# Will this change to a Trainium2 kernel pass its check?

The kernel runs 3 model parts in a row (siglip, confl, internlm) on the 8 cores of one Trainium2 chip. It is written with Tile and Bass and kept as a source tree under src/, which a build step joins into one file. The check builds it, runs it in the instruction-level simulator with the race detector on, and compares the outputs with a reference. The source before the change passes.

## The change

~~~diff
--- a/src/confl/last.py
+++ b/src/confl/last.py
@@ -77,10 +77,12 @@
         self.n = e.cf.send[i].shape[2] // 64
         self.bank = [(0 if i % 2 else 5) + j for j in range(self.n)]
         self.todo = [(j, k) for j in range(self.n) for k in range(4)]
-    def deal(self, count=None):
+    def deal(self, count=None, hidden=()):
         e, s = self.e, self.e.cf
         for j, k in self.todo[:count]:
             m = 3 * self.i + j
+            if hidden and j == 0:
+                e.nc.tensor.wait_ge(*hidden[k])
             op = e.nc.tensor.matmul(e.A.f32(self.bank[j], N), lhsT=s.f2down[:, k, m * 128 : (m + 1) * 128], rhs=s.hid[k][:, 0:N], start=k == 0, stop=k == 3)
             if k == 3:
                 self.full.append(self.pe(op))
@@ -106,21 +108,18 @@
     rs = s.rall[:].rearrange("p r t -> p (r t)")[:, 0:N]
     done = {}
     with e.tc.tile_critical(done=done):
+        ac(table(e, AF.Sqrt))
+        done[ac.at()] = aps(e.c.scrap)
         for m in range(4):
             ps = A.f32(m, N)
             nc.vector.wait_ge(pe.sem, pe(up(e, m, 1, A.f32(m, OTHERS, 64), slice(0, OTHERS))))
-            nc.scalar.wait_ge(dv.sem, dv(nc.vector.tensor_tensor(ps, ps, rs, OP.mult)))
-            ac(nc.scalar.activation(s.hid[m][:, 0:N], ps, AF.Silu, bias=bias(e, m)))
-            done[ac.at()] = aps(s.hid[m]) + banks(e, m)
-        done[ac.at()] += aps(s.cols2)
+            dv(nc.vector.tensor_tensor(ps, ps, rs, OP.mult))
         done[dv.at()] = aps(s.rall) + banks(e, 0, 1, 2, 3)
         done[pe.at()] = aps(s.f2up, s.hall1) + banks(e, 0, 1, 2, 3)
-        ac(table(e, AF.Sqrt))
-        done[ac.at()] = aps(e.c.scrap)
 def norm_ahead(e):
     nc, s, A, c = e.nc, e.cf, e.A, e.c
     pe, dv, ac = counts(e, "pe", "dv", "ac")
-    total, mean, var = A.f32(4, K, N16), A.f32(3, N16), A.f32(4, 144)[:, 128:144]
+    total, mean, var = A.f32(4, K, N16), A.f32(7, N16), A.f32(4, 144)[:, 128:144]
     rs = c.rs[:, 0:N16]
     done = {}
     with e.tc.tile_critical(done=done):
@@ -147,18 +146,22 @@
             op = nc.tensor.matmul(var, lhsT=c.ones_b[:], rhs=s.sqz[:, k, :], start=k == 0, stop=k == K - 1)
         nc.scalar.wait_ge(pe.sem, pe(op))
         nc.vector.wait_ge(ac.sem, ac(nc.scalar.activation(rs, var, AF.Sqrt, bias=c.eps[:, 1:2], scale=1.0 / D)))
+        ac(table(e, AF.Silu))
+        hidden = []
+        for m in range(4):
+            hidden.append((ac.sem, ac(nc.scalar.activation(s.hid[m][:, 0:N], A.f32(m, N), AF.Silu, bias=bias(e, m)))))
         for piece in pieces:
-            piece.deal()
+            piece.deal(hidden=hidden)
         nc.vector.wait_ge(dv.sem, dv(nc.vector.reciprocal(rs, rs)))
         nc.vector.wait_ge(dv.sem, scaled)
         nc.vector.wait_ge(dv.sem, dv(nc.vector.tensor_tensor(s.cgz[:], s.cgz[:], over(rs, K, N16), OP.mult)))
         dv(nc.vector.tensor_tensor(s.yz[:], s.cgz[:], spread(vec(s, "b_out"), N16), OP.add))
         done[dv.at()] = aps(s.yz)
-        done[ac.at()] = aps(s.cenz, s.sqz, c.rs, c.eps) + banks(e, 4)
+        done[ac.at()] = aps(s.cenz, s.sqz, c.rs, c.eps, c.scrap, s.cols2, *s.hid) + banks(e, 0, 1, 2, 3, 4)
         pieces[0].empty(dv, ac, (1,))
         pieces[1].empty(dv, ac, (0, 2))
         done[pe.at()] = aps(s.f2down, *s.hid, s.xmz, s.sqz, c.ident_b, c.ones_b) + banks(e, *range(8))
-        done[dv.at()] = pieces[0].used() + pieces[1].used() + aps(s.xz, s.cenz, s.cgz, c.rs, s.cols) + banks(e, 3, 4)
+        done[dv.at()] = pieces[0].used() + pieces[1].used() + aps(s.xz, s.cenz, s.cgz, c.rs, s.cols) + banks(e, 4)
         done[ac.at()] = pieces[0].used() + pieces[1].used()
     e.X.gather(s.zall[:], s.yz[:].rearrange("p m t -> p (m t)"), hold=True)
     for piece in pieces:
--- a/src/schedule.py
+++ b/src/schedule.py
@@ -27,7 +27,7 @@
     cf_load.vectors(e)
     il_load.vectors(e)
     cf_load.diagonals(e, range(0, 2))
-    e.stream.sent(e.sg.h0, e.sg.h1)
+    e.stream.sent(e.sg.h0)
     cf_load.weights_qkv(e)
     cf_load.weights_ffn1(e, "down")
     cache.load_keys(e, range(4, 8))
@@ -40,7 +40,7 @@
     cf_ffn.norm_first(e)
     cf_load.diagonals(e, range(2, 5))
     cache.turn_keys(e, range(0, 4), by_act=True, fill=2)
-    e.stream.sent(e.cf.h0, e.cf.h1, e.c.rs)
+    e.stream.sent(e.cf.h0)
     cf_load.weights_out(e)
     il_load.angles(e)
     cache.load_keys(e, range(8, 9))
@@ -54,7 +54,7 @@
     sg_ffn.send(e)
     cache.turn_keys(e, range(7, 9), by_act=True, fill=4)
     cf_load.diagonals(e, range(5, 8))
-    e.stream.sent(e.cf.h0, e.cf.h1)
+    e.stream.sent(e.cf.h0)
     cf_load.weights_pw1(e, 0)
     cf_load.weights_pw1(e, 1)
     cache.load_keys(e, range(9, 12))
@@ -77,28 +77,29 @@
     conv.finish(e)
     cf_ffn.norm_second(e)
     cf_ffn.residuals(e)
-    e.stream.came(e.cf.rall)
+    e.stream.sent(e.cf.h0)
+    cache.load_values(e, range(0, 1))
     sg_ffn.store(e)
     cache.turn_keys(e, (13, 12, 15, 14))
-    il_qkv.merge(e, range(5))
+    il_qkv.merge(e, range(6))
     keep_warm(e, 5, 1)
     last.ahead(e)
     last.ahead_down(e)
-    il_qkv.merge(e, range(5, 8))
+    il_qkv.merge(e, range(6, 8))
     e.stream.sent(e.cf.sendz)
-    cache.load_values(e, range(0, 1))
+    cache.load_values(e, range(1, 2))
     last.others(e)
     last.norm_ahead(e)
     e.stream.sent(e.cf.yz)
-    cache.load_values(e, range(1, 2))
+    cache.load_values(e, range(2, 3))
+    e.stream.sent(e.cf.send1)
+    cache.load_values(e, range(3, 4))
+    il_load.weights_out(e, 0)
+    il_load.weights_out(e, 1)
     il_attn.clear(e)
     keep_warm(e, 7, 0, e.il.w[7:])
 def internlm(e):
     il_qkv.qkv(e, last.Piece)
-    e.stream.sent(e.cf.send2)
-    cache.load_values(e, range(2, 4))
-    il_load.weights_out(e, 0)
-    il_load.weights_out(e, 1)
     il_attn.scores(e, lambda: last.sums(e))
     il_attn.mix(e, last.Norm)
     keep_warm(e, 2, 5)
~~~

## Review

The change moves the Silu activations of last.others into last.norm_ahead, moves the mean from bank 3 to bank 7, and reorders stream gates and value loads. This look opens src/confl/last.py around the hunks: which engine reads and writes each bank and which semaphore counts order those accesses?

~~~text
$ cat -n src/confl/last.py | sed -n '60,139p'
60	        done[pe.at()] = aps(s.f2down, *s.hidz) + banks(e, 5, 6)
61	        out = s.sendz[:].rearrange("p c (m a j) -> p m a c j", m=8, a=2)
62	        for i in range(2):
63	            src = A.f32(5 + i, 4, 2, 8, 8)
64	            engine, count, copy = ((nc.vector, dv, nc.vector.tensor_copy), (nc.scalar, ac, nc.scalar.copy))[i]
65	            engine.wait_ge(pe.sem, pe.n - 1 + i)
66	            for a in range(2):
67	                op = copy(out[:, 4 * i : 4 * i + 4, a], src[:, :, a])
68	            count(op)
69	            done[count.at()] = aps(s.sendz)
70	            count.behind(engine)
71	            done[count.at()] = banks(e, 5 + i)
72	    e.X.scatter(s.recvz[:], s.sendz[:])
73	    nc.gpsimd.tensor_copy(s.xbz[:].rearrange("p m (a j) -> p a m j", a=2), s.recvx[:, OTHERS:8, :].rearrange("p a (m j) -> p a m j", m=K))
74	class Piece:
75	    def __init__(self, e, i, pe):
76	        self.e, self.i, self.pe, self.full = e, i, pe, []
77	        self.n = e.cf.send[i].shape[2] // 64
78	        self.bank = [(0 if i % 2 else 5) + j for j in range(self.n)]
79	        self.todo = [(j, k) for j in range(self.n) for k in range(4)]
80	    def deal(self, count=None):
81	        e, s = self.e, self.e.cf
82	        for j, k in self.todo[:count]:
83	            m = 3 * self.i + j
84	            op = e.nc.tensor.matmul(e.A.f32(self.bank[j], N), lhsT=s.f2down[:, k, m * 128 : (m + 1) * 128], rhs=s.hid[k][:, 0:N], start=k == 0, stop=k == 3)
85	            if k == 3:
86	                self.full.append(self.pe(op))
87	        self.todo = self.todo[count:] if count else []
88	    def empty(self, dv, ac, by_dve):
89	        nc, e, piece = self.e.nc, self.e, self.e.cf.send[self.i]
90	        for j, bank in enumerate(self.bank):
91	            dst, src = piece[:, 0:OTHERS, j * 64 : (j + 1) * 64], e.A.f32(bank, OTHERS, 64)
92	            if j in by_dve:
93	                nc.vector.wait_ge(self.pe.sem, self.full[j])
94	                dv(nc.vector.tensor_copy(dst, src))
95	            else:
96	                nc.scalar.wait_ge(self.pe.sem, self.full[j])
97	                ac(nc.scalar.copy(dst, src))
98	    def used(self):
99	        return aps(self.e.cf.send[self.i]) + banks(self.e, *self.bank)
100	    def scatter(self):
101	        self.e.X.claim(f"recv{self.i}")
102	        self.e.X.scatter(self.e.cf.recv[self.i][:], self.e.cf.send[self.i][:])
103	def others(e):
104	    nc, s, A = e.nc, e.cf, e.A
105	    pe, dv, ac = counts(e, "pe", "dv", "ac")
106	    rs = s.rall[:].rearrange("p r t -> p (r t)")[:, 0:N]
107	    done = {}
108	    with e.tc.tile_critical(done=done):
109	        for m in range(4):
110	            ps = A.f32(m, N)
111	            nc.vector.wait_ge(pe.sem, pe(up(e, m, 1, A.f32(m, OTHERS, 64), slice(0, OTHERS))))
112	            nc.scalar.wait_ge(dv.sem, dv(nc.vector.tensor_tensor(ps, ps, rs, OP.mult)))
113	            ac(nc.scalar.activation(s.hid[m][:, 0:N], ps, AF.Silu, bias=bias(e, m)))
114	            done[ac.at()] = aps(s.hid[m]) + banks(e, m)
115	        done[ac.at()] += aps(s.cols2)
116	        done[dv.at()] = aps(s.rall) + banks(e, 0, 1, 2, 3)
117	        done[pe.at()] = aps(s.f2up, s.hall1) + banks(e, 0, 1, 2, 3)
118	        ac(table(e, AF.Sqrt))
119	        done[ac.at()] = aps(e.c.scrap)
120	def norm_ahead(e):
121	    nc, s, A, c = e.nc, e.cf, e.A, e.c
122	    pe, dv, ac = counts(e, "pe", "dv", "ac")
123	    total, mean, var = A.f32(4, K, N16), A.f32(3, N16), A.f32(4, 144)[:, 128:144]
124	    rs = c.rs[:, 0:N16]
125	    done = {}
126	    with e.tc.tile_critical(done=done):
127	        pieces = [Piece(e, i, pe) for i in range(2)]
128	        for r in range(8):
129	            op = nc.tensor.matmul(A.f32(4, 128), lhsT=c.ident_b[:], rhs=s.recvz[:, r, :], start=r == 0, stop=r == 7)
130	        nc.vector.wait_ge(pe.sem, pe(op))
131	        xm = dv(nc.vector.scalar_tensor_tensor(s.xmz[:], total, 0.5, s.xbz[:], op0=OP.mult, op1=OP.add))
132	        dv(nc.vector.scalar_tensor_tensor(s.xz[:], total, 0.5, s.xbz[:], op0=OP.mult, op1=OP.add))
133	        done[pe.at()] = aps(s.recvz)
134	        done[dv.at()] = aps(s.xbz, s.xmz)
135	        nc.tensor.wait_ge(dv.sem, xm)
136	        for k in range(K):
137	            op = nc.tensor.matmul(mean, lhsT=c.ones_b[:], rhs=s.xmz[:, k, :], start=k == 0, stop=k == K - 1)
138	        nc.vector.wait_ge(pe.sem, pe(op))
139	        nc.vector.wait_ge(dv.sem, dv.n)
~~~

Bank 3 and bank 4 are read in norm_ahead, and Piece gives piece 0 the banks from 5 and piece 1 the banks from 0, so the mean at bank 7 may meet piece 0. From that hunk, this look reads the rest of norm_ahead: what is awaited between the mean's readers and the matmuls of deal?

~~~text
$ cat -n src/confl/last.py | sed -n '138,215p'
138	        nc.vector.wait_ge(pe.sem, pe(op))
139	        nc.vector.wait_ge(dv.sem, dv.n)
140	        cen = dv(nc.vector.scalar_tensor_tensor(s.cenz[:], over(mean, K, N16), -1.0 / D, s.xz[:], op0=OP.mult, op1=OP.add))
141	        nc.scalar.wait_ge(dv.sem, cen)
142	        squared = ac(nc.scalar.activation(s.sqz[:], s.cenz[:], AF.Square))
143	        nc.vector.wait_ge(dv.sem, cen)
144	        scaled = dv(nc.vector.tensor_tensor(s.cgz[:], s.cenz[:], spread(vec(s, "g_out"), N16), OP.mult))
145	        nc.tensor.wait_ge(ac.sem, squared)
146	        for k in range(K):
147	            op = nc.tensor.matmul(var, lhsT=c.ones_b[:], rhs=s.sqz[:, k, :], start=k == 0, stop=k == K - 1)
148	        nc.scalar.wait_ge(pe.sem, pe(op))
149	        nc.vector.wait_ge(ac.sem, ac(nc.scalar.activation(rs, var, AF.Sqrt, bias=c.eps[:, 1:2], scale=1.0 / D)))
150	        for piece in pieces:
151	            piece.deal()
152	        nc.vector.wait_ge(dv.sem, dv(nc.vector.reciprocal(rs, rs)))
153	        nc.vector.wait_ge(dv.sem, scaled)
154	        nc.vector.wait_ge(dv.sem, dv(nc.vector.tensor_tensor(s.cgz[:], s.cgz[:], over(rs, K, N16), OP.mult)))
155	        dv(nc.vector.tensor_tensor(s.yz[:], s.cgz[:], spread(vec(s, "b_out"), N16), OP.add))
156	        done[dv.at()] = aps(s.yz)
157	        done[ac.at()] = aps(s.cenz, s.sqz, c.rs, c.eps) + banks(e, 4)
158	        pieces[0].empty(dv, ac, (1,))
159	        pieces[1].empty(dv, ac, (0, 2))
160	        done[pe.at()] = aps(s.f2down, *s.hid, s.xmz, s.sqz, c.ident_b, c.ones_b) + banks(e, *range(8))
161	        done[dv.at()] = pieces[0].used() + pieces[1].used() + aps(s.xz, s.cenz, s.cgz, c.rs, s.cols) + banks(e, 3, 4)
162	        done[ac.at()] = pieces[0].used() + pieces[1].used()
163	    e.X.gather(s.zall[:], s.yz[:].rearrange("p m t -> p (m t)"), hold=True)
164	    for piece in pieces:
165	        piece.scatter()
166	def sums(e):
167	    return f.sums(e, e.cf.recv[0:2], SUMS[0:2])
168	class Norm:
169	    def __init__(self, e, pe, dv, ac):
170	        self.e, self.pe, self.dv, self.ac = e, pe, dv, ac
171	        s = e.cf
172	        self.cen, self.cb, self.sq, self.rs = s.cen[:, :, 0:W], s.cb, s.sq[:, :, 0:W], e.c.rs[:, 0:W]
173	        self.mean, self.var = e.A.f32(7, W), e.A.f32(4, W)
174	        self.halves = ((0, 4), (4, 8))
175	    def total(self):
176	        s = self.e.cf
177	        op, _ = f.sums(self.e, s.recv[2:], SUMS[2:])
178	        self.e.nc.vector.wait_ge(self.pe.sem, self.pe(op))
179	        self.added = f.added(self.e, self.dv, s.recv, SUMS, 0.5, s.xb, [s.xm, s.xf])
180	    def center(self):
181	        nc, s, pe, dv, ac = self.e.nc, self.e.cf, self.pe, self.dv, self.ac
182	        nc.tensor.wait_ge(dv.sem, self.added[0])
183	        nc.vector.wait_ge(dv.sem, self.added[1])
184	        for k in range(K):
185	            op = nc.tensor.matmul(self.mean, lhsT=self.e.c.ones_b[:], rhs=s.xm[:, k, :], start=k == 0, stop=k == K - 1)
186	        nc.vector.wait_ge(pe.sem, pe(op))
187	        self.squares = []
188	        for a, b in self.halves:
189	            at = dv(nc.vector.scalar_tensor_tensor(self.cen[:, a:b, :], over(self.mean, 4, W), -1.0 / D, s.xf[:, a:b, :], op0=OP.mult, op1=OP.add))
190	            nc.scalar.wait_ge(dv.sem, at)
191	            self.squares.append(ac(nc.scalar.activation(self.sq[:, a:b, :], self.cen[:, a:b, :], AF.Square)))
192	    def variance(self):
193	        nc, pe, dv, ac = self.e.nc, self.pe, self.dv, self.ac
194	        for (a, b), at in zip(self.halves, self.squares):
195	            nc.tensor.wait_ge(ac.sem, at)
196	            for k in range(a, b):
197	                op = nc.tensor.matmul(self.var, lhsT=self.e.c.ones_b[:], rhs=self.sq[:, k, :], start=k == 0, stop=k == K - 1)
198	        nc.scalar.wait_ge(pe.sem, pe(op))
199	        nc.vector.wait_ge(ac.sem, ac(nc.scalar.activation(self.rs, self.var, AF.Sqrt, bias=self.e.c.eps[:, 1:2], scale=1.0 / D)))
200	        nc.vector.wait_ge(dv.sem, dv(nc.vector.reciprocal(self.rs, self.rs)))
201	        self.scaled = [dv(nc.vector.tensor_tensor(self.cb[:, a:b, :], self.cen[:, a:b, :], over(self.rs, 4, W), OP.mult)) for a, b in self.halves]
202	    def out(self, half):
203	        nc, s, dv, ac = self.e.nc, self.e.cf, self.dv, self.ac
204	        g, b = vec(s, "g_out"), vec(s, "b_out")
205	        for engine in (nc.vector, nc.scalar):
206	            engine.wait_ge(dv.sem, self.scaled[half])
207	        for k in range(4 * half, 4 * half + 4):
208	            o, x, gain, add = s.yT[:, k, :], self.cb[:, k, :], g[:, k : k + 1], b[:, k : k + 1]
209	            if k % 4 < 2:
210	                dv(nc.vector.tensor_scalar(o, x, gain, add, op0=OP.mult, op1=OP.add))
211	            else:
212	                ac(nc.scalar.activation(o, x, AF.Identity, bias=add, scale=gain))
213	    def used(self):
214	        s, c = self.e.cf, self.e.c
215	        return {
~~~

The reader of the mean feeds sqz, which the tensor engine awaits at line 145 before deal, so bank 7 closes within norm_ahead. Among the hazards that remain: the stream gates that changed, and value loads landing in memory still in use. From the schedule hunk, this look lists the definitions: where are sent, came and load_values?

~~~text
$ grep -rnE 'def (sent|came|load_values|table|counts|aps|banks|up|spot|at|behind|tile_critical|bias|merge|keep_warm|weights_out|weights_ffn1|clear)\b|stream\.(came|sent)|Stream\(' src
src/main.py:23:        self.stream = Stream(tc)
src/schedule.py:20:    e.stream.sent(e.sg.mixs)
src/schedule.py:30:    e.stream.sent(e.sg.h0, e.sg.h1)
src/schedule.py:43:    e.stream.sent(e.cf.h0, e.cf.h1, e.c.rs)
src/schedule.py:57:    e.stream.sent(e.cf.h0, e.cf.h1)
src/schedule.py:69:    e.stream.sent(e.cf.mixs)
src/schedule.py:80:    e.stream.came(e.cf.rall)
src/schedule.py:88:    e.stream.sent(e.cf.sendz)
src/schedule.py:92:    e.stream.sent(e.cf.yz)
src/schedule.py:98:    e.stream.sent(e.cf.send2)
src/internlm/attn.py:49:def clear(e):
src/internlm/cache.py:32:def load_values(e, chunks):
src/internlm/load.py:13:def weights_out(e, half):
src/internlm/qkv.py:4:def merge(e, ks):
src/common/stream.py:21:    def sent(self, *tiles):
src/common/stream.py:24:    def came(self, *tiles):
src/common/order.py:20:    def at(self, n=None):
src/common/order.py:22:    def behind(self, engine):
src/common/order.py:25:def counts(e, *names):
src/common/order.py:27:def table(e, func):
src/common/order.py:34:def keep_warm(e, bank, n, ahead=()):
src/common/order.py:42:def aps(*tensors):
src/common/order.py:44:def banks(e, *numbers):
src/common/ffn.py:6:def up(e, halls, rs, K, w, width, bias, func, hid, used):
src/common/exchange.py:11:    def sent(self, every, mine):
src/confl/last.py:12:def up(e, m, half, out, blocks):
src/confl/last.py:19:def bias(e, m):
src/confl/conv.py:8:def bias(e):
src/confl/load.py:47:def weights_ffn1(e, part):
src/confl/load.py:52:def weights_out(e):
src/siglip/ffn.py:13:def bias(e):
src/siglip/ffn.py:34:def up(e):
~~~

The grep put the stream's gates in src/common/stream.py lines 21 and 24 and the counters in src/common/order.py. From there, this look reads the stream: what does a gate wait on, and on which engine?

~~~text
$ cat -n src/common/stream.py | sed -n '1,60p'
1	RINGS = {"sync": 16, "scalar": 2, "gpsimd": 4}
2	class Stream:
3	    def __init__(self, tc):
4	        self.tc, self.turn = tc, dict.fromkeys(RINGS, 0)
5	        self.ring = {q: [tc.alloc_semaphore(f"load_{q}{i}") for i in range(n)] for q, n in RINGS.items()}
6	    def load(self, tile, parts, queue="sync"):
7	        sem = self.ring[queue][self.turn[queue] % RINGS[queue]]
8	        self.turn[queue] += 1
9	        with self.tc.tile_critical(done={(sem, 16 * len(parts)): [tile[:]]}):
10	            for out, src in parts:
11	                getattr(self.tc.nc, queue).dma_start(out=out, in_=src).then_inc(sem, 16)
12	    def whole(self, *items, queue="sync"):
13	        for tile, src in items:
14	            self.load(tile, [(tile[:], src)], queue)
15	    def rows(self, rows, parts):
16	        at, items = 0, []
17	        for vec, n, w in parts:
18	            items.append((rows[at : at + n, 0:w], vec.rearrange("(a b) -> a b", b=w)))
19	            at += n
20	        self.load(rows, items)
21	    def sent(self, *tiles):
22	        sync = self.tc.nc.sync
23	        sync.clobber_nop([sync.lower_ap(t[:]) for t in tiles])
24	    def came(self, *tiles):
25	        sync = self.tc.nc.sync
26	        sync.keepalive_nop([sync.lower_ap(t[:]) for t in tiles])
27	def blocks(ap):
28	    return ap.rearrange("(k p) f -> p k f", p=128)
~~~

The same grep put load_values in src/internlm/cache.py at line 32. This look, also from the schedule hunk, reads that file: which tile does each value chunk write, and is it loaded directly to its final place or through a staging tile?

~~~text
$ cat -n src/internlm/cache.py | sed -n '1,60p'
1	from src.common.order import aps, banks, busy, sems
2	CHUNKS, RUN, GROUP = 16, 8, 4
3	def load_keys(e, chunks):
4	    past = e.ins["internlm_k_past"].rearrange("b o s e -> (b o s) e")
5	    for c in chunks:
6	        e.stream.whole((e.il.KT[c], past[c * 1024 : c * 1024 + 1024, :].rearrange("(p j) e -> p j e", j=RUN)))
7	def turn_keys(e, chunks, by_act=False, fill=0):
8	    nc, A = e.nc, e.A
9	    pe, dv, ac = sems(e, "pe", "dv", "ac")
10	    for c in chunks:
11	        kt, bank = e.il.KT[c], 6 + c % 2
12	        on_act = by_act or c % 2
13	        who = ac if on_act else dv
14	        done = {(pe, 1): aps(e.c.ident_b) + banks(e, bank), (who, 1): [kt[:], *banks(e, bank)]}
15	        if fill:
16	            done[(pe, 2)] = aps(e.c.ones_b) + banks(e, 5)
17	        with e.tc.tile_critical(done=done):
18	            ps = A.bf(bank, 8, 128)
19	            for j in range(RUN):
20	                op = nc.tensor.transpose(ps[:, j, :], kt[:, j, :], e.c.ident_b[:])
21	            op.then_inc(pe, 1)
22	            if fill:
23	                busy(e, 5, fill).then_inc(pe, 1)
24	            dst = kt[:].rearrange("p b (j a) -> p j b a", j=RUN)
25	            src = ps.rearrange("p j (b a) -> p j b a", b=8)
26	            if on_act:
27	                nc.scalar.wait_ge(pe, 1)
28	                nc.scalar.copy(dst, src).then_inc(ac, 1)
29	            else:
30	                nc.vector.wait_ge(pe, 1)
31	                nc.vector.tensor_copy(dst, src).then_inc(dv, 1)
32	def load_values(e, chunks):
33	    past = e.ins["internlm_v_past"].rearrange("(t b) o (i q) e -> t (b o i) (q e)", b=GROUP, q=GROUP)
34	    for c in chunks:
35	        e.stream.load(e.il.V[c], [(e.il.V[c][:, m, :], past[8 * c + m]) for m in range(8)])
~~~

The gates are a clobbering and a keeping nop on the sync queue over tiles, and load_values writes the tile V[c] directly through that queue. Among the tiles that the changed gates name are h0, h1, send1, send2 and rall, and the changed value loads write V tiles. This look asks: where is each placed in src?

~~~text
$ grep -rnE '\bh[01]\b|"h"|\bh\{|send|\.rall|"rall|hall1|\bV\b|cols2|scrap' src
src/schedule.py:30:    e.stream.sent(e.sg.h0, e.sg.h1)
src/schedule.py:43:    e.stream.sent(e.cf.h0, e.cf.h1, e.c.rs)
src/schedule.py:54:    sg_ffn.send(e)
src/schedule.py:57:    e.stream.sent(e.cf.h0, e.cf.h1)
src/schedule.py:80:    e.stream.came(e.cf.rall)
src/schedule.py:88:    e.stream.sent(e.cf.sendz)
src/schedule.py:98:    e.stream.sent(e.cf.send2)
src/schedule.py:113:    read = (*i.V, *i.wo, *i.KT, *i.w, i.mixT, i.mall, c.recv0, c.recv1, c.recv2, c.recvx, c.recvz, c.zall, c.halo, c.mixr)
src/schedule.py:115:    sync.clobber_nop([sync.lower_ap(t[:]) for t in (i.mixT, c.send0, c.send1, c.send2)])
src/internlm/attn.py:37:        done[ac.at()] = aps(c.scrap)
src/internlm/attn.py:59:                lhsT = s.V[t // 8][:, t % 8, q * 128 : (q + 1) * 128]
src/internlm/attn.py:85:        done[pe.at()] = aps(s.pb, s.vb, s.pdiag, s.R, *s.V, c.ident_b) + banks(e, 0, 3)
src/internlm/plan.py:11:    **{f"V{c}": (W_A + 8192 * c, [128, 8, 512], BF) for c in range(4)},
src/internlm/cache.py:35:        e.stream.load(e.il.V[c], [(e.il.V[c][:, m, :], past[8 * c + m]) for m in range(8)])
src/internlm/qkv.py:56:        done[ac.at()] = aps(c.scrap)
src/common/proj.py:14:        (ac, 1): aps(c.scrap),
src/common/norm.py:18:        (ac, 4): aps(t.sq, t.cen, c.rs, c.eps, c.scrap) + banks(e, bank[1]), (ac, 4 + cut): aps(outs[0]), (ac, 5 + cut): aps(outs[1]),
src/common/norm.py:62:        (ac, 3): aps(c.rs), (ac, 4): aps(used["sq"], c.eps, c.scrap) + banks(e, bank[1]),
src/common/order.py:28:    return e.nc.scalar.activation(e.c.scrap[:, 1:2], e.c.scrap[:, 0:1], func)
src/common/attn.py:6:def attention(e, q, k, v, P, PT, nm, den, send, dh, pad, windows, fill, tensors, by_act):
src/common/attn.py:68:            rows = send(h, n)
src/common/attn.py:78:        (mo, 4 * len(groups)): aps(*tensors["send"]),
src/common/consts.py:15:    "scrap": (CONST + 6080, [128, 2], F32),
src/common/consts.py:28:    nc.gpsimd.memset(c.scrap[:], 1.0)
src/common/ffn.py:30:def down(e, hid, width, w, send, recv):
src/common/ffn.py:34:    for i, piece in enumerate(send):
src/common/ffn.py:69:    done = {(pe, n): aps(c.ident_b, *recv, *seeds) + banks(e, *bank), (dv, len(outs) * n): aps(*outs[1:], *used) + banks(e, *bank), (ac, 1): aps(c.scrap)}
src/common/exchange.py:15:    def scatter(self, recv, send):
src/common/exchange.py:16:        self.scattered(recv, send)()
src/common/exchange.py:17:    def scattered(self, recv, send):
src/common/exchange.py:20:            recv.rearrange("p r f -> p (r f)"), send.rearrange("p s f -> p (s f)"), remote_sem=sem, rearrange="R p (S f) -> S p (R f)", sizes={"S": 8}
src/common/exchange.py:35:    def neighbours(self, recv, send):
src/common/exchange.py:43:                        recv[:, 1 - side, :], send[:, side, :], remote_sem=sem, pid=to.peer_pid, routing_id=to.peer_routing_id, dma_engine_mask=to.peer_dma_mask
src/confl/proj.py:14:    used = {"src": [s.mixr, s.mixT], "x": [s.xw], "cols": [s.cols2], "out": [s.xa], "copy": [s.xaw]}
src/confl/proj.py:15:    bv = s.cols2[:, COL2["b_v"] : COL2["b_v"] + 8]
src/confl/last.py:21:    return e.cf.cols2[:, b : b + 1]
src/confl/last.py:26:    rs = s.rall[:].rearrange("p r t -> p (r t)")[:, N:512]
src/confl/last.py:37:        done[pe.at()] = aps(s.f2up, s.hall0, s.hall1) + banks(e, 0, 1, 2, 3, 4, 7)
src/confl/last.py:45:        done[dv.at()] = aps(s.rall) + banks(e, 4, 7)
src/confl/last.py:46:        done[ac.at()] += aps(s.cols2) + banks(e, 4, 7)
(98 lines in all)
~~~

The value tiles sit at W_A plus 8192 bytes per chunk in src/internlm/plan.py line 11, a fixed offset, so an earlier load can meet whoever else lies in W_A. From that line, this look reads the plan: which other tiles have offsets there?

~~~text
$ cat -n src/internlm/plan.py | sed -n '1,60p'
1	from src.common.arena import BF, CONST, F32, KT, MID, W_A, W_B, W_C
2	OLD = W_A + 32768
3	PLAN = {
4	    "rows": (MID + 11520, [128, 128], BF),
5	    "cols": (CONST + 5952, [128, 16], F32),
6	    "cos": (CONST + 1824, [128, 64], BF),
7	    "sin": (CONST + 1952, [128, 64], BF),
8	    "wqkv": (OLD, [128, 16, 512], BF),
9	    **{f"wo{h}": (W_C + 16384 + 4096 * h, [128, 8, 256], BF) for h in range(2)},
10	    **{f"KT{c}": (KT + 2048 * c, [128, 8, 128], BF) for c in range(16)},
11	    **{f"V{c}": (W_A + 8192 * c, [128, 8, 512], BF) for c in range(4)},
12	    "z": (MID + 2048, [128, 8, 128], BF),
13	    "sq": (MID + 4096, [128, 8, 128], BF),
14	    "rowsz": (MID + 6144, [128, 1024], BF),
15	    "mall": (OLD, [128, 8, 256], BF),
16	    "qr": (OLD + 4096, [128, 3, 128], F32),
17	    "t1": (OLD + 5632, [128, 3, 128], F32),
18	    "t2": (OLD + 7168, [128, 3, 128], F32),
19	    "small": (OLD + 8704, [128, 128], F32),
20	    "vb": (OLD + 9216, [128, 128], BF),
21	    "qT": (OLD + 9472, [128, 2, 128], BF),
22	    "st": (OLD + 9984, [128, 2, 128], F32),
23	    "pf": (OLD + 11008, [128, 2, 128], F32),
24	    "pb": (OLD + 12032, [128, 2, 128], BF),
25	    "R": (MID + 16384, [128, 32, 4, 8], BF),
26	    "pdiag": (OLD + 13056, [128, 128, 2], BF),
27	    "mixT": (OLD + 13568, [128, 256], BF),
28	    "yall": (W_B + 4096, [128, 8, 256], BF),
29	    **{f"w{k}": (W_B + 8192 + 1024 * k, [128, 512], BF) for k in range(8)},
30	    **{f"tmp{i}": (MID + 8192 + 2048 * i, [128, 512], F32) for i in range(2)},
31	}
32	ARRIVALS = ("mall", "yall")
~~~

From the name W_A, this look asks: which tiles in the conformer's plan are placed there, and where do the h, hid, send and rall tiles of the conformer lie?

~~~text
$ grep -rnE 'W_A|W_B|h0|hid|send|rall|cols2|TileSlot|plan\.|"(xm|xf|yz|h1)|^[A-Z_]+, ?[A-Z_]+.* = |^(CONST|IO|ACT)[A-Z_]* =' src/confl/plan.py
1:from src.common.arena import ACT, BF, CONST, F32, MID, W_A, W_B, W_C
11:    "cols2": (CONST + 2944, [128, 36], F32),
16:    "f1up": (W_B, [128, K, 512], BF),
17:    "f1down": (W_B + 8192, [128, 4, 1024], BF),
20:    "pw1a": (W_A + 16384, [128, 4, 2048], BF),
21:    "pw1b": (W_A + 32768, [128, 4, 2048], BF),
22:    "pw2a": (W_B, [128, 4, 1024], BF),
23:    "pw2b": (W_B + 8192, [128, 4, 1024], BF),
27:    "xf": (ACT, [128, K, W], F32),
31:    "h0": (ACT + 7840, [128, 4, W], BF),
32:    "h1": (ACT + 8352, [128, 4, W], BF),
35:    **{f"hid{m}": (ACT + 22528 + 1024 * m, [128, 512], BF) for m in range(4)},
36:    "rall": (ACT + 18432, [128, 8, W], F32),
37:    "xm": (ACT + 50432, [128, K, W], BF),
39:    **{f"send{i}": (ACT + 27648 + 3072 * i, [128, 8, 192 if i < 2 else 128], BF) for i in range(3)},
66:    "recvx": (W_B, [128, 8, 64], F32),
67:    "recvz": (W_B + 2048, [128, 8, 128], BF),
69:    "sendz": (MID + 4096, [128, 8, 128], BF),
70:    **{f"hidz{m}": (MID + 6144 + 256 * m, [128, 128], BF) for m in range(4)},
75:    "yz": (MID + 30464, [128, K, 16], BF),
76:    "xmz": (ACT + 46080, [128, K, 16], BF),
82:ARRIVALS = ("mixr", "hall0", "hall1", "rall", "recv0", "recv1", "recv2", "recvx", "recvz", "halo", "zall", "yall")
~~~

V2 and V3 span W_A plus 16384 to 32768, where pw1a lies, and wo0 and wo1 start at W_C plus 16384 and W_C plus 20480. Both loads now precede il_qkv.qkv, where last.Piece is passed. From those offsets, this look reads the conformer's plan: do f2down, f2up or other late tiles share those bytes?

~~~text
$ cat -n src/confl/plan.py | sed -n '1,80p'
1	from src.common.arena import ACT, BF, CONST, F32, MID, W_A, W_B, W_C
2	from src.confl.config import K, PAD, W, WW
3	PLAN = {
4	    "rows": (MID + 8448, [128, 128], BF),
5	    "rows2": (MID + 11776, [128, 128], BF),
6	    "bpw": (CONST + 768, [128, 16], F32),
7	    "rows3": (MID + 8704, [128, 128], BF),
8	    "cst": (MID + 8960, [128, 2, 4, 32], BF),
9	    "rep": (MID + 9472, [128, 2, 4, 128], BF),
10	    "cols": (CONST + 2432, [128, 128], F32),
11	    "cols2": (CONST + 2944, [128, 36], F32),
12	    "b16": (CONST + 5664, [128, 128], BF),
13	    "taps": (CONST + 3104, [128, 120], F32),
14	    "cos": (CONST + 3584, [128, 512], BF),
15	    "sin": (CONST + 4608, [128, 512], BF),
16	    "f1up": (W_B, [128, K, 512], BF),
17	    "f1down": (W_B + 8192, [128, 4, 1024], BF),
18	    "wqkv": (W_C, [128, K, 384], BF),
19	    "wo": (W_C + 6144, [128, K, 1024], BF),
20	    "pw1a": (W_A + 16384, [128, 4, 2048], BF),
21	    "pw1b": (W_A + 32768, [128, 4, 2048], BF),
22	    "pw2a": (W_B, [128, 4, 1024], BF),
23	    "pw2b": (W_B + 8192, [128, 4, 1024], BF),
24	    "f2up": (W_C, [128, K, 512], BF),
25	    "f2down": (W_C + 8192, [128, 4, 1024], BF),
26	    **{f"diag{k}": (MID + 3840 * k, [128, 15, 128], BF) for k in range(8)},
27	    "xf": (ACT, [128, K, W], F32),
28	    "xb": (ACT + 2048, [128, K, W], F32),
29	    "cen": (ACT + 4096, [128, K, WW], F32),
30	    "sq": (ACT + 6592, [128, K, WW], BF),
31	    "h0": (ACT + 7840, [128, 4, W], BF),
32	    "h1": (ACT + 8352, [128, 4, W], BF),
33	    "hall0": (ACT + 9216, [128, 8, 4 * W], BF),
34	    "hall1": (ACT + 13312, [128, 8, 4 * W], BF),
35	    **{f"hid{m}": (ACT + 22528 + 1024 * m, [128, 512], BF) for m in range(4)},
36	    "rall": (ACT + 18432, [128, 8, W], F32),
37	    "xm": (ACT + 50432, [128, K, W], BF),
38	    "cb": (ACT + 51456, [128, K, W], BF),
39	    **{f"send{i}": (ACT + 27648 + 3072 * i, [128, 8, 192 if i < 2 else 128], BF) for i in range(3)},
40	    **{f"recv{i}": (ACT + 36864 + 3072 * i, [128, 8, 192 if i < 2 else 128], BF) for i in range(3)},
41	    "hs": (ACT + 20480, [128, 2, K, PAD], F32),
42	    "halo": (ACT + 22528, [128, 2, K, PAD], F32),
43	    "qraw": (ACT + 27648, [128, 2, 512], BF),
44	    "k": (ACT + 29696, [128, 512], BF),
45	    "q0": (ACT + 30720, [128, 512], BF),
46	    "q1": (ACT + 48416, [128, 512], BF),
47	    "t1": (ACT + 31744, [128, 2, 512], BF),
48	    "t2": (ACT + 36864, [128, 2, 512], BF),
49	    "v": (ACT + 40960, [128, 4, 2, 65], BF),
50	    "P": (ACT + 9216, [128, 5, 512], BF),
51	    "small": (ACT + 20928, [128, 64], F32),
52	    "PT": (ACT + 31744, [128, 2, 4, 526], BF),
53	    "mixs": (ACT + 42016, [78, 8, 128], BF),
54	    "vT": (ACT + 44064, [128, 512], BF),
55	    "mixr": (ACT + 45088, [78, 8, 128], BF),
56	    "mixT": (ACT + 21184, [128, K, WW], BF),
57	    "xw": (ACT + 31744, [128, K, WW], F32),
58	    "xa": (ACT + 34240, [128, K, WW], F32),
59	    "sig": (ACT + 36736, [128, K, WW], F32),
60	    **{f"u{g}": (ACT + 39232 + 640 * g, [128, 4, WW], BF) for g in range(2)},
61	    "cv": (ACT + 27648, [128, K, W], F32),
62	    "hn": (ACT + 29696, [128, 4, W], BF),
63	    **{f"us{i}": (ACT + 40480 + 512 * i, [128, 4, W], BF) for i in range(2)},
64	    "xaw": (ACT + 22528, [128, K, WW], BF),
65	    **{f"hw{i}": (ACT + 25024 + 640 * i, [128, 4, WW + 1], BF) for i in range(2)},
66	    "recvx": (W_B, [128, 8, 64], F32),
67	    "recvz": (W_B + 2048, [128, 8, 128], BF),
68	    "xs": (MID + 2048, [128, 8, 64], F32),
69	    "sendz": (MID + 4096, [128, 8, 128], BF),
70	    **{f"hidz{m}": (MID + 6144 + 256 * m, [128, 128], BF) for m in range(4)},
71	    "xz": (MID + 7168, [128, K, 16], F32),
72	    "cenz": (MID + 7680, [128, K, 16], F32),
73	    "cgz": (MID + 29696, [128, K, 16], F32),
74	    "sqz": (MID + 30208, [128, K, 16], BF),
75	    "yz": (MID + 30464, [128, K, 16], BF),
76	    "xmz": (ACT + 46080, [128, K, 16], BF),
77	    "xbz": (ACT + 46336, [128, K, 16], F32),
78	    "yT": (ACT + 25600, [128, K, W], BF),
79	    "zall": (MID, [128, 8, 128], BF),
80	    "yall": (MID + 8192, [128, 6, 512], BF),
~~~

The same offsets may be held by SigLIP as well, whose store runs next to the new first value load. From W_A and W_C, this look asks: which SigLIP tiles are placed there, and at which line is the store?

~~~text
$ grep -rnE 'W_A|W_C|W_B|MID|ACT|def store|keepalive|clobber' src/siglip
src/siglip/plan.py:1:from src.common.arena import ACT, BF, CONST, F32, KT, MID, W_A
src/siglip/plan.py:9:    **{f"wqkv{j}": (W_A + 2592 * j, [128, K, 144], BF) for j in range(3)},
src/siglip/plan.py:10:    "wo": (W_A + 7776, [128, K, 1152], BF),
src/siglip/plan.py:11:    "wup": (W_A + 28512, [128, K, FF], BF),
src/siglip/plan.py:12:    "wdown": (W_A + 37728, [128, 4, 1152], BF),
src/siglip/plan.py:14:    "wdownx": (MID + 23040, [LEFT, 2, 1152], BF),
src/siglip/plan.py:18:    **{n: (ACT + 27648 + 1024 * i, [128, 512], BF) for i, n in enumerate(("q0", "q1", "k0", "k1"))},
src/siglip/plan.py:19:    "v": (ACT + 31744, [128, 4, 2, 73], BF),
src/siglip/plan.py:21:    "PT": (ACT + 36000, [128, 2, 4, 512], BF),
src/siglip/plan.py:22:    "small": (ACT + 51584, [128, 64], F32),
src/siglip/plan.py:23:    "top": (ACT + 51840, [128, 16], F32),
src/siglip/plan.py:24:    "mixs": (ACT + 44512, [64, 8, 144], BF),
src/siglip/plan.py:25:    "mixr": (ACT + 46816, [64, 8, 144], BF),
src/siglip/plan.py:26:    "xo": (ACT + 49120, [64, 1152], BF),
src/siglip/plan.py:27:    "mixT": (ACT, [128, K, W], BF),
src/siglip/plan.py:28:    "ga16": (ACT + 51424, [128, 2, K], BF),
src/siglip/plan.py:29:    "ga": (ACT + 51488, [128, 2, K], F32),
src/siglip/plan.py:30:    "x1": (ACT + 1152, [128, K, W], F32),
src/siglip/plan.py:31:    "xb": (ACT + 3456, [128, K, W], F32),
src/siglip/plan.py:32:    "rall": (ACT + 5760, [128, 8, W], F32),
src/siglip/plan.py:33:    "sq": (ACT + 8064, [128, K, W], BF),
src/siglip/plan.py:34:    "hall0": (ACT + 9216, [128, 8, 4 * W], BF),
src/siglip/plan.py:35:    "hall1": (ACT + 13312, [128, 8, 5 * W], BF),
src/siglip/plan.py:36:    "h0": (ACT + 18432, [128, 4, W], BF),
src/siglip/plan.py:37:    "h1": (ACT + 18944, [128, 5, W], BF),
src/siglip/plan.py:38:    **{f"hid{m}": (ACT + 19584 + 1024 * m, [128, 512], BF) for m in range(4)},
src/siglip/plan.py:39:    "hidx": (ACT + 23680, [LEFT, 2, W], BF),
src/siglip/plan.py:40:    "xm": (ACT + 24704, [128, K, W], BF),
src/siglip/plan.py:41:    **{f"send{i}": (ACT + 27648 + 3072 * i, [128, 8, 192], BF) for i in range(3)},
src/siglip/plan.py:42:    **{f"recv{i}": (ACT + 36864 + 3072 * i, [128, 8, 192], BF) for i in range(3)},
src/siglip/plan.py:43:    "yT": (ACT + 47264, [128, K, W], BF),
src/siglip/plan.py:44:    "yn": (ACT + 50432, [128, 576], BF),
src/siglip/plan.py:45:    "yall": (W_A, [128, 8, 576], BF),
src/siglip/ffn.py:56:def store(e):
~~~

wo0 at W_C plus 16384 begins where f2down ends (8192 plus 4*1024*2), so that overlap is closed. SigLIP's yall at W_A covers 8*576*2 = 9216 bytes, overlapping V0, whose load now precedes sg_ffn.store. From the grep's line 56, this look asks: does store read yall, and what does send do?

~~~text
$ cat -n src/siglip/ffn.py | sed -n '34,80p'
34	def up(e):
35	    s = e.sg
36	    f.up(e, s.hall, s.rall, K, s.wup, FF, s.up[:, 0:4], AF.Gelu_apprx_tanh, s.hid, [s.up])
37	def down(e):
38	    s = e.sg
39	    f.down(e, s.hid, FF, s.wdown, s.send, s.recv)
40	def total(e):
41	    s = e.sg
42	    def seed(ps, m0, size):
43	        for j in range(size):
44	            for k in range(2):
45	                lhsT = s.wdownx[:, k, (m0 + j) * 128 : (m0 + j + 1) * 128]
46	                e.nc.tensor.matmul(ps[:, j * W : (j + 1) * W], lhsT=lhsT, rhs=s.hidx[:, k, :], start=j + k == 0, stop=False, skip_group_check=True)
47	    f.total(e, s.recv, 1.0, s.xb, [s.yT], [s.xb], seed, [s.wdownx, s.hidx])
48	    e.X.grant_pieces(s.recv)
49	def turned(e):
50	    s = e.sg
51	    proj.back(e, s.yT, K, W, s.yn, [5, 6], {"src": s.yT, "out": s.yn})
52	def send(e):
53	    s = e.sg
54	    e.nc.gpsimd.tensor_copy(s.yall[:, 0, :], s.yn[:])
55	    e.X.to_first((s.yall[:], s.yn[:]))
56	def store(e):
57	    proj.store(e, e.outs[0], e.sg.yall)
~~~

Line 54 writes yall in send and store hands yall to proj.store, with V0's load now between them; those lines did not show the read itself. From that call and the plans' offsets, this look asks: how does proj.store read its tile, and are tiles at fixed offsets opened in slots or allocated raw?

~~~text
$ grep -rnE 'def (store|to_first|place|open|tile|sb|__getattr__)\b|yall|SBUF|sbuf|alloc_|release|slot|W_A|nc\.sync|dma_start|tile_from|add_tensor|class (Arena|Tiles|Place|Plan)' src/common
src/common/proj.py:66:def store(e, out, every, queue="sync"):
src/common/proj.py:70:            getattr(e.nc, queue).dma_start(out=out[:, c * F : (c + 1) * F].rearrange("(r p) f -> p r f", p=64), in_=every[64 * c : 64 * c + 64, :, :])
src/common/arena.py:7:W_A = 6144
src/common/arena.py:18:class Arena:
src/common/arena.py:21:        self.slab = nc.alloc_sbuf_tensor("slab", [128, TOTAL + 32], mybir.dt.uint8)
src/common/arena.py:22:        self.bank = [nc.alloc_psum_tensor(f"bank{i}", [128, 512], F32) for i in range(8)]
src/common/arena.py:23:    def place(self, name, shape, dtype, offset):
src/common/arena.py:27:        return self.nc.alloc_sbuf_tensor_at(name, list(shape), dtype, offset=BASE + offset)
src/common/arena.py:34:class Placed:
src/common/stream.py:5:        self.ring = {q: [tc.alloc_semaphore(f"load_{q}{i}") for i in range(n)] for q, n in RINGS.items()}
src/common/stream.py:11:                getattr(self.tc.nc, queue).dma_start(out=out, in_=src).then_inc(sem, 16)
src/common/stream.py:22:        sync = self.tc.nc.sync
src/common/stream.py:25:        sync = self.tc.nc.sync
src/common/order.py:10:    return {n: tc.alloc_semaphore(n) for n in SEMS}
src/common/attn.py:10:    width, slots = windows[0][4], P.shape[1]
src/common/attn.py:31:        if i >= slots:
src/common/attn.py:32:            nc.scalar.wait_ge(tt, i - slots + 1)
src/common/attn.py:33:        nc.scalar.activation(P[:, i % slots, :], scores(i), AF.Exp, bias=nm[:, i : i + 1]).then_inc(pp, 1)
src/common/attn.py:40:            op = nc.tensor.transpose(pt[:, kt, :], P[:, i % slots, kt * 128 : (kt + 1) * 128], e.c.ident_b[:])
src/common/exchange.py:23:    def to_first(self, *parts):
src/common/exchange.py:56:        signal = self.cc.remote_sem_update_broadcast(sem, release=[b[:] for b in buffers])
~~~

The grep answered both parts: proj.store reads its tile with dma_start (src/common/proj.py line 70, default queue sync), and tiles come from alloc_sbuf_tensor_at at a fixed offset (src/common/arena.py line 27). V0 and yall therefore share the bytes from W_A. The check is to show whether the store reads bytes that the V0 load replaced.

## Verdict

1. The change moves the hid activations into norm_ahead, the mean to bank 7, and loads V0 before sg_ffn.store, behind sent(cf.h0).
2. Bank 7: DVE reads the mean at last.py:140, Square waits for that count (141), PE waits for squared (145), and piece 0 is dealt later. Closed.
3. hid and banks 0 to 2: piece 0 is dealt first, and its j == 0 matmuls wait on each of the four activations before piece 1 overwrites banks 0 to 2. Closed within the section; the handover from others to norm_ahead rests on Tile's bookkeeping, which was not opened. Likely sound.
4. wo0 starts at W_C+16384, where f2down ends. Closed. The send1 gate and its queue were not followed to the exchange: open, of lower weight.
5. V0 covers W_A to W_A+8192 (internlm/plan.py:11). SigLIP's yall covers W_A to W_A+9216 (siglip/plan.py:45). sg_ffn.send fills yall at schedule.py:54; sg_ffn.store reads it through proj.store (proj.py:70). Before the change, store stood ahead of the V0 load, so the load had to follow that read. Now the load stands ahead.
6. arena.py:27 allocates at fixed offsets, so no slot separates the two. Ordering by bytes in program order likely makes the store follow the load. The heaviest risk likely fires: the store reads yall where the bytes are V0's.

Forecast: bad read.

## The check

~~~text
tile_stack_siglip_confl_internlm.py: 37 modules, 2108 lines
E   concourse.bass_interp.WorkerFailure: Worker process crashed during simulation: 1 (exit code 1)
E   Worker 1 raised RuntimeError: Attempt to read data for sbuf tensor timed_kernel/sg_yall_160 (id: 73) accessed memory that's potentially conflicting with
E     - timed_kernel/il_V0_281 (debug: Some(OpDebugInfo(OpDebugInfoData { op_name: None, tensorizer_id: None, filename: Some("tile_stack_siglip_confl_internlm.py"), lineno: Some(30), bass_funcname: Some("common_arena__Arena.place"), kernel_name: Some("test_tile_stack_siglip_confl_internlm:timed_kernel"), 
E    [len(self.mem_ids) = 224]
E   caused by RuntimeError: in instruction I-3972: OpDebugInfo(OpDebugInfoData { op_name: None, tensorizer_id: None, filename: Some("tile_stack_siglip_confl_internlm.py"), lineno: Some(854), bass_funcname: Some("common_proj__store.<locals>.body"), kernel_name: Some("test_tile_stack_siglip_confl_internlm:timed_kernel"), 
1 failed
~~~

## Finding the cause

The run stopped on worker 1 in proj.store: the read of sg_yall met bytes of il_V0, which confirms the overlap from W_A. From that instruction, this look reads the changed schedule: which call stands between the V0 load and the store, and what else runs in the order around them?

~~~text
$ cat -n src/schedule.py | sed -n '48,118p'
48	    cf_qkv.prepare(e)
49	    cache.turn_keys(e, range(4, 7), by_act=True)
50	    cf_ffn.total(e)
51	    cf_qkv.normed(e)
52	    sg_ffn.turned(e)
53	    cf_qkv.halo(e)
54	    sg_ffn.send(e)
55	    cache.turn_keys(e, range(7, 9), by_act=True, fill=4)
56	    cf_load.diagonals(e, range(5, 8))
57	    e.stream.sent(e.cf.h0)
58	    cf_load.weights_pw1(e, 0)
59	    cf_load.weights_pw1(e, 1)
60	    cache.load_keys(e, range(9, 12))
61	    cf_qkv.qkv(e)
62	    arrived = cf_attn.attention(e)
63	    cf_proj.window(e)
64	    conv.bias(e)
65	    cache.turn_keys(e, (9, 10, 11), fill=2)
66	    arrived()
67	    cf_qkv.release(e)
68	    cf_proj.project(e)
69	    e.stream.sent(e.cf.mixs)
70	    cf_load.weights_pw2(e, 0)
71	    cf_load.weights_pw2(e, 1)
72	    cache.load_keys(e, range(12, 16))
73	    cf_load.weights_ffn2(e)
74	    conv.gate(e)
75	    il_load.weights_qkv(e)
76	    conv.taps(e)
77	    conv.finish(e)
78	    cf_ffn.norm_second(e)
79	    cf_ffn.residuals(e)
80	    e.stream.sent(e.cf.h0)
81	    cache.load_values(e, range(0, 1))
82	    sg_ffn.store(e)
83	    cache.turn_keys(e, (13, 12, 15, 14))
84	    il_qkv.merge(e, range(6))
85	    keep_warm(e, 5, 1)
86	    last.ahead(e)
87	    last.ahead_down(e)
88	    il_qkv.merge(e, range(6, 8))
89	    e.stream.sent(e.cf.sendz)
90	    cache.load_values(e, range(1, 2))
91	    last.others(e)
92	    last.norm_ahead(e)
93	    e.stream.sent(e.cf.yz)
94	    cache.load_values(e, range(2, 3))
95	    e.stream.sent(e.cf.send1)
96	    cache.load_values(e, range(3, 4))
97	    il_load.weights_out(e, 0)
98	    il_load.weights_out(e, 1)
99	    il_attn.clear(e)
100	    keep_warm(e, 7, 0, e.il.w[7:])
101	def internlm(e):
102	    il_qkv.qkv(e, last.Piece)
103	    il_attn.scores(e, lambda: last.sums(e))
104	    il_attn.mix(e, last.Norm)
105	    keep_warm(e, 2, 5)
106	    cf_out.turned(e)
107	    il_out.rows(e)
108	    keep_warm(e, 2, 4)
109	    il_out.store_rows(e)
110	    il_out.output(e)
111	    cf_out.store(e)
112	    il_out.store(e)
113	    sync, c, i = e.nc.sync, e.cf, e.il
114	    read = (*i.V, *i.wo, *i.KT, *i.w, i.mixT, i.mall, c.recv0, c.recv1, c.recv2, c.recvx, c.recvz, c.zall, c.halo, c.mixr)
115	    sync.keepalive_nop([sync.lower_ap(t[:]) for t in read])
116	    sync.clobber_nop([sync.lower_ap(t[:]) for t in (i.mixT, c.send0, c.send1, c.send2)])
117	def run(e):
118	    siglip(e)
~~~

Line 81 loads V0 and line 82 stores yall, which line 54 began to fill; that is the order in which the message places the clash. From line 82, this look reads proj.store: on which queue does its read go?

~~~text
$ cat -n src/common/proj.py | sed -n '50,75p'
50	def back(e, src, K, W, out, bank, used):
51	    nc, c, A = e.nc, e.c, e.A
52	    pe, dv, ac = counts(e, "pe", "dv", "ac")
53	    cut = K * 64
54	    done = {}
55	    with e.tc.tile_critical(done=done):
56	        for half, (blocks, engine, count) in enumerate(((range((cut + 127) // 128), nc.vector, dv), (range(cut // 128, K), nc.scalar, ac))):
57	            ps = A.bf(bank[half], len(blocks), 128)[0:W]
58	            for i, k in enumerate(blocks):
59	                op = nc.tensor.transpose(ps[:, i, :], src[:, k, :], c.ident_b[:])
60	            engine.wait_ge(pe.sem, pe(op))
61	            first = half * cut - blocks[0] * 128
62	            copy = engine.copy if half else engine.tensor_copy
63	            count(copy(out[64 * half : 64 * half + W, :], ps.rearrange("p k f -> p (k f)")[:, first : first + cut]))
64	            done[count.at()] = aps(used["out"]) + banks(e, bank[half])
65	        done[pe.at()] = aps(used["src"], c.ident_b) + banks(e, *bank)
66	def store(e, out, every, queue="sync"):
67	    F = every.shape[2]
68	    def body():
69	        for c in range(2):
70	            getattr(e.nc, queue).dma_start(out=out[:, c * F : (c + 1) * F].rearrange("(r p) f -> p r f", p=64), in_=every[64 * c : 64 * c + 64, :, :])
71	    e.X.on_first(queue, body)
~~~

The schedule's line 54 has yn sent into yall through X.to_first, which the earlier grep put at src/common/exchange.py line 23. From there, this look asks: when are yall's bytes from the other cores counted as arrived, and what makes a later access wait for them?

~~~text
$ cat -n src/common/exchange.py | sed -n '1,72p'
1	from concourse import mybir
2	from concourse.replica_groups import get_cc_xor_peer_info
3	class Exchange:
4	    def __init__(self, tc, cc):
5	        self.tc, self.cc, self.used, self.credits = tc, cc, 0, {}
6	    def _sem(self):
7	        self.used += 1
8	        return self.cc.sems[self.used - 1]
9	    def gather(self, every, mine, hold=False):
10	        self.sent(every, mine)(hold)
11	    def sent(self, every, mine):
12	        sem = self._sem()
13	        inc = self.cc.remote_dma_broadcast_einops(every, mine, remote_sem=sem, repeat="R p f -> S p R f")
14	        return lambda hold=False: self.cc.wait_inc(sem, inc, acquire=[every], block_collective=hold)
15	    def scatter(self, recv, send):
16	        self.scattered(recv, send)()
17	    def scattered(self, recv, send):
18	        sem = self._sem()
19	        inc = self.cc.remote_dma_broadcast_einops(
20	            recv.rearrange("p r f -> p (r f)"), send.rearrange("p s f -> p (s f)"), remote_sem=sem, rearrange="R p (S f) -> S p (R f)", sizes={"S": 8}
21	        )
22	        return lambda hold=False: self.cc.wait_inc(sem, inc, acquire=[recv], block_collective=hold)
23	    def to_first(self, *parts):
24	        sems = [self._sem() for _ in parts]
25	        for arm in self.tc.SwitchCoreId([mybir.EngineType.Pool], n=128):
26	            r = arm.logical % 8
27	            for sem, (every, mine) in zip(sems, parts):
28	                to = {s: get_cc_xor_peer_info(arm.logical - r + s, s, node_id_4=arm.node_id_4) for s in range(1, every.shape[1])}
29	                if r in to:
30	                    self.cc.remote_dma(
31	                        every[:, r, :], mine, remote_sem=sem, pid=to[r].peer_pid, routing_id=to[r].peer_routing_id, dma_engine_mask=to[r].peer_dma_mask
32	                    )
33	                if r == 0:
34	                    self.cc.wait_inc(sem, sum(t.peer_dma_mask.bit_count() for t in to.values()), acquire=[every])
35	    def neighbours(self, recv, send):
36	        sem = self._sem()
37	        for arm in self.tc.SwitchCoreId([mybir.EngineType.Pool], n=128):
38	            r, came = arm.logical % 8, 0
39	            for side, peer in enumerate((r - 1, r + 1)):
40	                if peer in range(8):
41	                    to, back = (get_cc_xor_peer_info(arm.logical - r + s, r ^ peer, node_id_4=arm.node_id_4) for s in (r, peer))
42	                    self.cc.remote_dma(
43	                        recv[:, 1 - side, :], send[:, side, :], remote_sem=sem, pid=to.peer_pid, routing_id=to.peer_routing_id, dma_engine_mask=to.peer_dma_mask
44	                    )
45	                    came += back.peer_dma_mask.bit_count()
46	                else:
47	                    self.tc.nc.gpsimd.memset(recv[:, side, :], 0.0)
48	            self.cc.wait_inc(sem, came, acquire=[recv])
49	    def on_first(self, queue, body):
50	        engines = {"sync": [mybir.EngineType.SP], "scalar": [mybir.EngineType.Activation, mybir.EngineType.SP]}[queue]
51	        for arm in self.tc.SwitchCoreId(engines, n=128):
52	            if arm.logical % 8 == 0:
53	                body()
54	    def grant(self, name, *buffers):
55	        sem = self._sem()
56	        signal = self.cc.remote_sem_update_broadcast(sem, release=[b[:] for b in buffers])
57	        self.credits[name] = (sem, signal.ins.remote_sem_inc())
58	    def grant_pieces(self, recv):
59	        for i, piece in enumerate(recv):
60	            self.grant(f"recv{i}", piece)
61	    def claim(self, name):
62	        if name in self.credits:
63	            self.cc.wait_inc(*self.credits.pop(name), block_collective=True)
64	    def centred(self, halls, rall, h, rs):
65	        self.claim("hall")
66	        for every, mine in zip(halls, h):
67	            self.gather(every[:], mine[:].rearrange("p k t -> p (k t)"))
68	        return self.sent(rall[:], rs)
~~~

The exchange's lines answer the arrival question: to_first names yall in the acquire of the wait_inc in core 0's arm (line 34), and proj.store issues its DMA only on the first core (line 52), default queue sync. Nothing there protects yall from an earlier V0 load. Does placing the store directly ahead of that load, with the new gate kept, let the check pass?

The message names sg_yall, read in proj.store (src/common/proj.py line 70), and il_V0 as the tensor whose bytes lie there. yall occupies W_A to W_A+9216 (src/siglip/plan.py line 45), V0 W_A to W_A+8192 (src/internlm/plan.py line 11), both placed at fixed offsets by src/common/arena.py line 27. sg_ffn.send fills yall at src/schedule.py line 54. The change put cache.load_values(e, range(0, 1)) at line 81, ahead of sg_ffn.store(e) at line 82; before, the store preceded that load. Accesses to shared bytes likely keep program order, so the load overwrites the gathered rows first and the store on core 0 then reads V0's bytes. Timing plays no part: the order in the source is wrong.

~~~diff
--- a/src/schedule.py
+++ b/src/schedule.py
@@ -78,8 +78,8 @@
     cf_ffn.norm_second(e)
     cf_ffn.residuals(e)
     e.stream.sent(e.cf.h0)
+    sg_ffn.store(e)
     cache.load_values(e, range(0, 1))
-    sg_ffn.store(e)
     cache.turn_keys(e, (13, 12, 15, 14))
     il_qkv.merge(e, range(6))
     keep_warm(e, 5, 1)
~~~

The read of sg_yall should find its own bytes, since the store now precedes the V0 load and the load likely waits for the store's DMA to finish. The kernel likely passes; the send1 gate and the handover from others to norm_ahead remain the parts not followed to the end.

~~~text
tile_stack_siglip_confl_internlm.py: 37 modules, 2108 lines
Relative error of output 0 in the simulator: 3.686e-03
Relative error of output 1 in the simulator: 5.297e-03
Relative error of output 2 in the simulator: 6.355e-03
1 passed
~~~

The fix was run again with one part left out at a time (lines of the changed kernel):
- src/schedule.py:81: needed; without it: E   AssertionError: relative error 1.000000e+00 > 2e-2 in output 0
- src/schedule.py:82: needed; without it: E   concourse.bass_interp.WorkerFailure: Worker process crashed during simulation: 1 (exit code 1)

## Why

In src/schedule.py the change placed the V0 load directly ahead of sg_ffn.store. SigLIP's yall (W_A to W_A+9216, src/siglip/plan.py) and V0 (W_A to W_A+8192, src/internlm/plan.py) share bytes. sg_ffn.send fills yall earlier, and proj.store reads it by DMA on the sync queue, on the first core. The changed kernel stopped on worker 1, core 0, in proj.store: the read of sg_yall met bytes of il_V0. Swapping just those two lines, with the rest of the change kept, passed; with the removal of the later store left out, worker 1 crashed again. The runs do not isolate what keeps the V0 load behind the store's DMA.

In these runs, a store of yall after the V0 load failed; the store ahead of that load held, in the original source and in the version that passed.

Read before the verdict: src/confl/last.py:60-139, src/confl/last.py:138-215, src/common/stream.py:1-60, src/internlm/cache.py:1-60, src/internlm/plan.py:1-60, src/confl/plan.py:1-80, src/siglip/ffn.py:34-80.
